# Will this change to a Trainium2 kernel pass its check?

The kernel runs 3 model parts in a row (gte, moonl, ernie) on the 8 cores of one Trainium2 chip. It is written with Tile and Bass and kept as a source tree under src/, which a build step joins into one file. The check builds it, runs it in the instruction-level simulator with the race detector on, and compares the outputs with a reference. The source before the change passes.

## The change

~~~diff
--- a/src/common/exchange.py
+++ b/src/common/exchange.py
@@ -2,7 +2,8 @@
 ARMS = 128
 SENT = 16
 FIRST_BITS = {1: 16, 2: 16, 3: 16, 4: 8, 5: 8, 6: 8, 7: 8}
-FIRST_GOT = sum(FIRST_BITS.values())
+FIRST_GOT_BY_DIE = [sum(n for r, n in FIRST_BITS.items() if r // 4 == d) for d in range(2)]
+FIRST_GOT = sum(FIRST_GOT_BY_DIE)
 GOT = 16
 def to_all(k, dst, src, arrived, sent, kind, pattern, **sizes):
     k.nc.gpsimd.remote_dma_broadcast_einops(dst, src, remote_sem=arrived, local_sem=sent, sizes=sizes or None, **{kind: pattern})
@@ -25,13 +26,16 @@
     first = PhysicalAddress.from_phys(logical_to_physical_core_id(arm.logical - arm.logical % 8))
     return first, get_dma_mask_from_physical(arm.pa.phys, first.phys)
 def to_first(k, slots, src, arrived):
+    pair = arrived if isinstance(arrived, tuple) else (arrived,)
+    gains = FIRST_GOT_BY_DIE if len(pair) > 1 else [FIRST_GOT]
     for arm in k.nc.gpsimd.switch_core_id(n=ARMS):
         r = arm.logical % 8
         if r:
             first, mask = route_to_first(arm)
             assert mask.bit_count() == FIRST_BITS[r], (arm.logical, mask)
-            k.nc.gpsimd.remote_dma(slots[r], src, remote_sem=arrived, local_sem=k.s.sent, pid=first.pnc, routing_id=first.rid, dma_engine_mask=mask)
-            k.nc.gpsimd.sem_inc(arrived, FIRST_GOT)
+            k.nc.gpsimd.remote_dma(slots[r], src, remote_sem=pair[r // 4 % len(pair)], local_sem=k.s.sent, pid=first.pnc, routing_id=first.rid, dma_engine_mask=mask)
+            for sem, n in zip(pair, gains):
+                k.nc.gpsimd.sem_inc(sem, n)
         if r == 0 or FIRST_BITS[r] < SENT:
             k.nc.gpsimd.sem_inc(k.s.sent, SENT - FIRST_BITS.get(r, 0))
 
--- a/src/common/fill.py
+++ b/src/common/fill.py
@@ -9,6 +9,8 @@
     def __call__(self, n):
         for _ in range(n):
             self.taken += next(self.steps, self) is not self
+    def beat(self, i, every):
+        self(i % every == every - 1)
     def to(self, n):
         self(n - self.taken)
     def rest(self):
--- a/src/common/sems.py
+++ b/src/common/sems.py
@@ -8,11 +8,11 @@
     "mtd", "op", "gt", "up", "ga", "hd", "dn", "pt", "su",
     "ro", "mt8", "mtp", "mtc", "lt", "la", "lx", "lz", "ltt", "rk", "rq", "qx", "lp", "kn", "ke", "qo_d", "qo_a", "ko", "rx", "y1", "y3",
     "fh", "fg", "fa", "fd", "fp", "fs", "mz",
-    "kp", "kev_a", "kev_d", "eq", "er", "erp", "es", "em", "emp", "ew", "ev", "en", "eo", "er2", "er3", "ex", "eg", "eh", "ed", "ef", "ey",
+    "kp", "kev_a", "kev_d", "ep", "er", "em", "ew", "en", "er3", "ex", "eh", "ed", "ef", "ey",
     "rwp", "rw", "rwa",
-    "hi", "xa", "xx1", "xp1_1", "xp1_2", "xp1_3", "l0", "xk", "xl", "xn", "xr", "xm", "xx2", "xp2_1", "xp2_2", "xp2_3", "l1", "xf1", "xp3_1", "xp3_2", "xp3_3", "xo", "xh", "x2A", "xf", "sent",
+    "hi", "xa", "xx1", "xp1_1", "xp1_2", "xp1_3", "l0", "xk", "xl", "xn", "xr", "xm", "xx2", "xp2_1", "xp2_2", "xp2_3", "l1", "l1b", "xf1", "xp3_1", "xp3_2", "xp3_3", "xo", "xh", "x2A", "xf", "sent",
     "s_mix", "s_x1", "s_part", "s_lat", "s_mmix", "s_h2", "s_mpart", "s_f1", "s_f2",
-    "done0", "done1", "done2",
+    "done0", "done1", "done1b", "done2",
 )
 def make(tc):
     s = SimpleNamespace(**{n: tc.alloc_semaphore(n) for n in NAMES})
--- a/src/ernie/attn.py
+++ b/src/ernie/attn.py
@@ -1,6 +1,6 @@
 from src.common.isa import ACT, ALU, AX, spread
 from src.common.stream import landed
-from src.ernie.config import COLS, NK, SCALE, SEQ, SPLIT
+from src.ernie.config import COLS, LESS, MAXIMA, MIXED, NEW_LESS, NK, SCALE, SCORES, SEQ, SPLIT, SUMS
 PARTS = ((6, 0, SPLIT), (7, SPLIT, NK - SPLIT))
 def bank(k, part):
     b, _, n = PARTS[part]
@@ -17,44 +17,46 @@
         pe.matmul(new[:, 8 * j : 8 * j + 8], e.eq6[:, 8, j : j + 1].to_broadcast([128, 128]), q, start=j == 0, stop=j == SEQ - 1)
     for part, (_, first, n) in enumerate(PARTS):
         for t in range(n):
+            k.fill(1)
             for j in range(SEQ):
                 last = pe.matmul(bank(k, part)[:, t, 8 * j : 8 * j + 8], e.kT[:, 11 * j + first + t, :], e.eq6[:, 0:8, j], start=t == 0 and j == 0, stop=t == n - 1 and j == SEQ - 1)
-        last.then_inc(s.es, 1)
+        last.then_inc(s.ep, 1)
     k.fill(6)
     pe.wait_ge(s.em, 4)
-    pe.transpose(k.bank.f32(4, 128, rows=(0, COLS)), e.m1[:], k.c.id_f[:]).then_inc(s.emp, 1)
+    pe.transpose(k.bank.f32(4, 128, rows=(0, COLS)), e.m1[:], k.c.id_f[:]).then_inc(s.ep, 1)
     k.fill(4)
     pe.wait_ge(s.em, 6)
     for part, (_, _, n) in enumerate(PARTS):
-        pe.matmul(bank(k, part), k.c.ones[:COLS, :], spread(e.dg[:], 1, n), start=False, stop=True, skip_group_check=True).then_inc(s.emp, 1)
-    pe.matmul(new, k.c.ones[:COLS, :], e.dg[:], start=False, stop=True, skip_group_check=True).then_inc(s.emp, 1)
+        pe.matmul(bank(k, part), k.c.ones[:COLS, :], spread(e.dg[:], 1, n), start=False, stop=True, skip_group_check=True).then_inc(s.ep, 1)
+    pe.matmul(new, k.c.ones[:COLS, :], e.dg[:], start=False, stop=True, skip_group_check=True).then_inc(s.ep, 1)
     k.fill(5)
     pe.wait_ge(s.ew, 2)
     for t in range(NK):
         last = pe.matmul(k.bank.f32(4, COLS), k.c.ones[:], e.pT[:, t, :], start=t == 0, stop=t == NK - 1)
-    last.then_inc(s.ev, 1)
+    last.then_inc(s.ep, 1)
     for j in range(SEQ):
+        k.fill(1)
         for t in range(NK):
             last = pe.matmul(k.bank.f32(6, COLS)[:, 8 * j : 8 * j + 8], e.vc[:, j, t, :], e.pT[:, t, 8 * j : 8 * j + 8], start=t == 0, stop=t == NK - 1)
-    last.then_inc(s.ev, 1)
-    k.fill(3)
+    last.then_inc(s.ep, 1)
+    k.fill.to(96)
 def act(k):
     act, e, s = k.nc.scalar, k.e, k.s
     for part, (_, first, n) in enumerate(PARTS):
-        act.wait_ge(s.emp, 2 + part)
+        act.wait_ge(s.ep, LESS[part])
         act.activation(e.pT[:, first : first + n, :], bank(k, part), ACT.Exp, scale=SCALE).then_inc(s.ew, 1)
-    act.wait_ge(s.emp, 4)
+    act.wait_ge(s.ep, NEW_LESS)
     act.activation(e.pn[:], k.bank.f32(5, COLS), ACT.Exp, scale=SCALE).then_inc(s.ew, 1)
 def dve(k):
     dve, e, s = k.nc.vector, k.e, k.s
     for part, dst in enumerate((e.m1, e.m2)):
-        dve.wait_ge(s.es, part + 1)
+        dve.wait_ge(s.ep, SCORES[part])
         dve.tensor_reduce(dst[:], bank(k, part).rearrange("p t c -> p c t"), axis=AX.X, op=ALU.max).then_inc(s.em, 1)
     dve.wait_ge(s.em, 1)
     dve.tensor_tensor(e.m1[:], e.m1[:], k.bank.f32(5, COLS), op=ALU.max).then_inc(s.em, 1)
     dve.wait_ge(s.em, 3)
     dve.tensor_tensor(e.m1[:], e.m1[:], e.m2[:], op=ALU.max).then_inc(s.em, 1)
-    dve.wait_ge(s.emp, 1)
+    dve.wait_ge(s.ep, MAXIMA)
     dve.tensor_reduce(e.m3[:], k.bank.f32(4, 128, rows=(0, COLS)), axis=AX.X, op=ALU.max).then_inc(s.em, 1)
     dve.wait_ge(s.em, 5)
     dve.tensor_scalar(e.dg[:], k.c.id[:COLS, :COLS], e.m3[:], -1.0, op0=ALU.mult, op1=ALU.mult).then_inc(s.em, 1)
@@ -63,11 +65,11 @@
     groups = lambda ap: ap.rearrange("p (j g) -> p j g", g=8)
     dve.wait_ge(s.ew, 3)
     dve.tensor_tensor(groups(e.pvn[:]), groups(e.pn[:]), spread(e.qk[:, 9, :], 2, 8), op=ALU.mult).then_inc(s.en, 1)
-    dve.wait_ge(s.ev, 1)
+    dve.wait_ge(s.ep, SUMS)
     dve.tensor_tensor(e.tot[:], k.bank.f32(4, COLS), e.pn[:], op=ALU.add).then_inc(s.en, 1)
     dve.wait_ge(s.en, 2)
     dve.reciprocal(e.tot[:], e.tot[:]).then_inc(s.en, 1)
-    dve.wait_ge(s.ev, 2)
+    dve.wait_ge(s.ep, MIXED)
     dve.tensor_tensor(e.pvn[:], k.bank.f32(6, COLS), e.pvn[:], op=ALU.add).then_inc(s.en, 1)
     dve.wait_ge(s.en, 4)
     dve.tensor_tensor(e.emix[:], e.pvn[:], e.tot[:], op=ALU.mult).then_inc(s.en, 1)
--- a/src/ernie/config.py
+++ b/src/ernie/config.py
@@ -4,4 +4,5 @@
 SPLIT = 6
 FT = 3
 SCALE = 0.088388348
+PROJ, SWAP, SCORES, MAXIMA, LESS, NEW_LESS, SUMS, MIXED, OUT, ROWS, TURNED, GATE, UP, DOWN, TOTAL = 1, 2, (3, 4), 5, (6, 7), 8, 9, 10, 11, 12, 13, 14, 15, 16, 17
 
--- a/src/ernie/mlp.py
+++ b/src/ernie/mlp.py
@@ -2,7 +2,7 @@
 from src.common.exchange import FIRST_GOT
 from src.common.isa import ACT, ALU
 from src.common.stream import landed
-from src.ernie.config import FT
+from src.ernie.config import DOWN, FT, GATE, TOTAL, UP
 def pe(k):
     pe, e, s = k.nc.tensor, k.e, k.s
     for name in ("ewg", "ewu", "ewd"):
@@ -13,25 +13,25 @@
         for f in range(FT):
             for t in range(8):
                 last = pe.matmul(out[:, f], w[:, t, f * 128 : f * 128 + 128], e.h2A[:, t, :], start=t == 0, stop=t == 7)
-        last.then_inc(s.eg, 1)
+        last.then_inc(s.ep, 1)
     pe.wait_ge(s.eh, 2)
     y = k.bank.f32(7, 192).rearrange("p (t n) -> p t n", t=8)
     for m in range(8):
         for f in range(FT):
             last = pe.matmul(y[:, m, :], e.ewd[:, f, m * 128 : m * 128 + 128], e.ehid[:, f, :], start=f == 0, stop=f == FT - 1)
-    last.then_inc(s.ed, 1)
+    last.then_inc(s.ep, 1)
 def act(k):
     act, e, s = k.nc.scalar, k.e, k.s
-    act.wait_ge(s.eg, 1)
+    act.wait_ge(s.ep, GATE)
     act.activation(e.eact[:], k.bank.f32(4, 72), ACT.Silu).then_inc(s.eh, 1)
-    act.wait_ge(s.ed, 1)
+    act.wait_ge(s.ep, DOWN)
     act.copy(e.epart[:], k.bank.f32(7, 192)).then_inc(s.ed, 1)
 def dve(k):
     dve, e, s = k.nc.vector, k.e, k.s
-    dve.wait_ge(s.eg, 2)
+    dve.wait_ge(s.ep, UP)
     dve.wait_ge(s.eh, 1)
     dve.tensor_tensor(e.ehid[:].rearrange("p f n -> p (f n)"), e.eact[:], k.bank.f32(5, 72), op=ALU.mult).then_inc(s.eh, 1)
-    dve.wait_ge(s.ed, 2)
+    dve.wait_ge(s.ed, 1)
     dve.tensor_copy(e.parts[:, 0, :], e.epart[:]).then_inc(s.ef, 1)
 def clear(k):
     k.nc.gpsimd.wait_ge(k.s.ko, 2)
@@ -42,7 +42,7 @@
     k.nc.gpsimd.wait_ge(k.s.ones, 7)
 def pool(k):
     e, s = k.e, k.s
-    k.nc.gpsimd.wait_ge(s.ed, 2)
+    k.nc.gpsimd.wait_ge(s.ed, 1)
     exchange.to_first(k, [e.parts[:, r, :] for r in range(8)], e.epart[:], s.xf)
 def finish_pe(k):
     pe, e, s = k.nc.tensor, k.e, k.s
@@ -50,8 +50,8 @@
     pe.wait_ge(s.xf, FIRST_GOT)
     for r in range(8):
         last = pe.matmul(k.bank.f32(6, 192), k.c.id[:], e.parts[:, r, :], start=r == 0, stop=r == 7)
-    last.then_inc(s.ey, 1)
-    pe.wait_ge(s.ey, 2)
+    last.then_inc(s.ep, 1)
+    pe.wait_ge(s.ey, 1)
     for half in range(2):
         for t in range(4):
             last = pe.transpose(k.bank.bf(4 + half, 512, rows=(0, 24))[:, t * 128 : t * 128 + 128], e.yT[:, 4 * half + t, :], k.c.id[:])
@@ -59,7 +59,7 @@
 def finish_dve(k):
     dve, e, s = k.nc.vector, k.e, k.s
     dve.wait_ge(s.x2A, FIRST_GOT)
-    dve.wait_ge(s.ey, 1)
+    dve.wait_ge(s.ep, TOTAL)
     out = e.yT[:].rearrange("p t (i r) -> p t r i", i=3)
     dve.tensor_tensor(out, k.bank.f32(6, 192).rearrange("p (t r i) -> p t r i", t=8, r=8), e.x2A[:].rearrange("p r (t i) -> p t r i", t=8), op=ALU.add).then_inc(s.ey, 1)
     dve.wait_ge(s.rwp, 4)
--- a/src/ernie/oproj.py
+++ b/src/ernie/oproj.py
@@ -4,6 +4,7 @@
 from src.common.isa import ACT, ALU, cast, spread
 from src.common.norms import act_rstd
 from src.common.stream import landed
+from src.ernie.config import OUT, ROWS, TURNED
 def out(k):
     return k.bank.f32(7, 48).rearrange("p (t n) -> p t n", t=8)
 def pe(k):
@@ -13,22 +14,22 @@
     for m in range(8):
         for g in range(8):
             last = pe.matmul(out(k)[:, m, :], e.ewo[:, g, m * 128 : m * 128 + 128], e.emix[:, g::8], start=g == 0, stop=g == 7)
-    last.then_inc(s.eo, 1)
-    k.fill(18)
+    last.then_inc(s.ep, 1)
+    k.fill(48)
     pe.wait_ge(s.nq, 6)
     for t in range(8):
         last = pe.matmul(k.bank.f32(5, 3), k.c.ones[:], e.esq2[:, t, :], start=t == 0, stop=t == 7)
     last.then_inc(s.ns, 1)
-    k.fill(6)
+    k.fill(24)
     pe.wait_ge(s.no, 7)
     for t in range(8):
         last = pe.transpose(k.bank.bf(4, 1024, rows=(0, 3))[:, t * 128 : t * 128 + 128], e.eh2[:, t, :], k.c.id[:])
-    last.then_inc(s.er2, 1)
-    k.fill.to(192)
+    last.then_inc(s.ep, 1)
+    k.fill.rest()
     pe.wait_ge(s.xh, GOT)
     for t in range(8):
         last = pe.transpose(k.bank.bf(6, 192)[:, 24 * t : 24 * t + 24], e.h2R[:, t * 128 : t * 128 + 128], k.c.id[:24, :24])
-    last.then_inc(s.er2, 1)
+    last.then_inc(s.ep, 1)
 def act(k):
     act, e, s = k.nc.scalar, k.e, k.s
     act.wait_ge(s.ex, 3)
@@ -37,7 +38,7 @@
     act_rstd(k, k.bank.f32(5, 3), 1024, k.c.eps[:, 1:2], 5, e.ers2[:])
 def dve(k):
     dve, e, s = k.nc.vector, k.e, k.s
-    dve.wait_ge(s.eo, 1)
+    dve.wait_ge(s.ep, OUT)
     dve.tensor_copy(e.xoS[:], out(k)[:, :, 3:6]).then_inc(s.ex, 1)
     dve.tensor_tensor(e.ex2[:], out(k)[:, :, 0:3], e.x6[:, 0], op=ALU.add).then_inc(s.ex, 1)
     dve.wait_ge(s.ex, 2)
@@ -51,11 +52,11 @@
     dve.tensor_tensor(e.eh2[:], e.exg2[:], spread(e.ers2[:], 1, 8), op=ALU.mult).then_inc(s.no, 1)
 def dve_rows(k):
     dve, e, s = k.nc.vector, k.e, k.s
-    dve.wait_ge(s.er2, 1)
+    dve.wait_ge(s.ep, ROWS)
     dve.tensor_copy(e.hrow[:], k.bank.bf(4, 1024, rows=(0, 3))).then_inc(s.er3, 1)
 def dve_all(k):
     dve, e, s = k.nc.vector, k.e, k.s
-    dve.wait_ge(s.er2, 2)
+    dve.wait_ge(s.ep, TURNED)
     dve.tensor_copy(e.h2A[:].rearrange("p t n -> p (t n)"), k.bank.bf(6, 192)).then_inc(s.er3, 1)
 def pool(k):
     pool, e, s = k.nc.gpsimd, k.e, k.s
--- a/src/ernie/qkv.py
+++ b/src/ernie/qkv.py
@@ -2,6 +2,7 @@
 from src.common.isa import ACT, ALU, cast, spread
 from src.common.norms import act_rstd
 from src.common.stream import landed
+from src.ernie.config import PROJ, SWAP
 def act(k):
     act, e, s = k.nc.scalar, k.e, k.s
     act.wait_ge(s.y3, 1)
@@ -23,10 +24,11 @@
         w, first = ((e.ewq, 128 * j), (e.ewk, 0), (e.ewv, 0))[max(0, j - 7)]
         for t in range(8):
             last = pe.matmul(ps[:, j], w[:, t, first : first + 128], e.eh6[:, :, t, :], start=t == 0, stop=t == 7)
-    last.then_inc(s.eq, 1)
+            k.fill.beat(t, 5)
+    last.then_inc(s.ep, 1)
     k.fill(3)
     pe.wait_ge(s.er, 1)
-    pe.matmul(k.bank.f32(5, 54), k.c.swap_f[:], e.qk[:, 0:9].rearrange("p j n -> p (j n)"), start=True, stop=True).then_inc(s.erp, 1)
+    pe.matmul(k.bank.f32(5, 54), k.c.swap_f[:], e.qk[:, 0:9].rearrange("p j n -> p (j n)"), start=True, stop=True).then_inc(s.ep, 1)
     k.fill(2)
 def dve(k):
     dve, e, s = k.nc.vector, k.e, k.s
@@ -35,11 +37,11 @@
     dve.wait_ge(s.ng, 5)
     dve.wait_ge(s.nr, 5)
     dve.tensor_tensor(e.eh6[:], e.exg[:], spread(e.ers[:].rearrange("p (s n) -> p s n", s=2), 2, 8), op=ALU.mult).then_inc(s.no, 1)
-    dve.wait_ge(s.eq, 1)
+    dve.wait_ge(s.ep, PROJ)
     dve.tensor_copy(e.qk[:].rearrange("p j n -> p (j n)"), k.bank.f32(4, 60)).then_inc(s.er, 1)
     dve.wait_ge(s.er, 1)
     dve.tensor_scalar(e.et[:], e.qk[:, 0:9], k.c.ecs[:, 0:1], None, op0=ALU.mult).then_inc(s.er, 1)
     dve.wait_ge(s.er, 2)
-    dve.wait_ge(s.erp, 1)
+    dve.wait_ge(s.ep, SWAP)
     dve.scalar_tensor_tensor(e.eq6[:].rearrange("p j n -> p (j n)"), k.bank.f32(5, 54), k.c.ecs[:, 1:2], e.et[:].rearrange("p j n -> p (j n)"), op0=ALU.mult, op1=ALU.add).then_inc(s.er, 1)
 
--- a/src/moonl/first.py
+++ b/src/moonl/first.py
@@ -45,6 +45,7 @@
     for f in range(len(HIDDEN)):
         for i in range(8):
             last = pe.matmul(out[:, i], m.mwd[:, f, i * 128 : i * 128 + 128], m.fhid[:, f, :], start=f == 0 and i == 0, stop=f == len(HIDDEN) - 1 and i == 7)
+        k.fill(1)
     last.then_inc(s.fd, 1)
     k.fill(24)
 def act(k):
--- a/src/moonl/plan.py
+++ b/src/moonl/plan.py
@@ -1,6 +1,6 @@
 from src.common.arena import ACTS, ACTS_END, END, KB, LAND, LAND_END, W1, W2, W3, stack
 from src.common.isa import BF, F32, P
-KEEP = stack(LAND + 16 * KB, LAND_END, ("land1", (64, 8, 1024), BF), ("latA", (P, 8, 2, 64), BF), ("krA", (96, 8, 64), BF), ("qA", (96, 8, 128), BF))
+KEEP = stack(LAND + 16 * KB, LAND_END, ("land1", (64, 4, 1024), BF), ("land1b", (64, 4, 1024), BF), ("latA", (P, 8, 2, 64), BF), ("krA", (96, 8, 64), BF), ("qA", (96, 8, 128), BF))
 MLP = {**stack(W1, W2, ("mwd", (P, 6, 1024), BF)), **stack(W2, W3, ("mwg", (P, 8, 704), BF), ("mwu", (P, 8, 704), BF))}
 OUT = stack(W3 + 34 * KB, END, ("mwo", (P, 8, 1024), BF))
 IN = stack(W3, W3 + 34 * KB, ("wq9", (P, 9, 12, 128), BF), ("wkv", (P, 8, 288), BF), ("lift", (P, 2, 2, 128), BF), ("tab", (64, 2, 16), BF), ("tab8", (64, 2, 8, 16), BF))
--- a/src/moonl/rows.py
+++ b/src/moonl/rows.py
@@ -1,4 +1,7 @@
 from src.common import exchange
+from src.common.exchange import FIRST_GOT_BY_DIE
+def landing(k, r):
+    return (k.m.land1, k.m.land1b)[r // 4][:, r % 4, :]
 def half(k, x):
     return k.bank.bf(2 + x, 512, rows=(0, 64))
 def pe(k):
@@ -19,9 +22,15 @@
     dve, m, s = k.nc.vector, k.m, k.s
     dve.wait_ge(s.rw, 3)
     dve.wait_ge(s.rwa, 1)
-    dve.tensor_copy(m.land1[:, 0, :], m.mrows[:]).then_inc(s.rw, 1)
+    dve.tensor_copy(landing(k, 0), m.mrows[:]).then_inc(s.rw, 1)
 def pool(k):
     k.nc.gpsimd.wait_ge(k.s.rw, 3)
     k.nc.gpsimd.wait_ge(k.s.rwa, 1)
-    exchange.to_first(k, [k.m.land1[:, r, :] for r in range(8)], k.m.mrows[:], k.s.l1)
+    exchange.to_first(k, [landing(k, r) for r in range(8)], k.m.mrows[:], (k.s.l1, k.s.l1b))
+def pool_done(k):
+    pool, s = k.nc.gpsimd, k.s
+    pool.wait_ge(s.rw, 4)
+    for arrived, n, done in ((s.l1, FIRST_GOT_BY_DIE[0], s.done1), (s.l1b, FIRST_GOT_BY_DIE[1], s.done1b)):
+        pool.wait_ge(arrived, n)
+        pool.sem_inc(done, 1)
 
--- a/src/schedule.py
+++ b/src/schedule.py
@@ -38,9 +38,8 @@
     items += [gate(s.s_lat, 4 * SENT), gate(s.mz, 1)] + m_loads.down_w(k) + e_loads.key_value_w(k)
     items += [gate(s.kev_a, 8), gate(s.kev_d, 9)] + e_loads.queries(k)
     items += [gate(s.s_mmix, SENT)] + values
-    out = e_loads.out_w(k)
-    items += [gate(s.s_f1, 3 * SENT), gate(s.s_h2, 3 * SENT)] + out[:2]
-    items += [gate(s.s_f2, 4 * SENT)] + out[2:] + e_loads.gate_w(k) + e_loads.down_w(k) + e_loads.up_w(k)
+    items += [gate(s.s_f2, 4 * SENT)] + e_loads.out_w(k)
+    items += e_loads.gate_w(k) + e_loads.up_w(k) + e_loads.down_w(k)
     return items
 def sp(k):
     nc, s = k.nc, k.s
@@ -78,13 +77,10 @@
     m_oproj.pool(k)
     m_first.pool(k)
     e_oproj.pool(k)
-    m_mlp.pool(k, (0, 1))
+    m_mlp.pool(k, (0, 1, 2))
     e_mlp.pool(k)
-    m_mlp.pool(k, (2,))
     m_rows.pool(k)
-    nc.gpsimd.wait_ge(s.rw, 4)
-    nc.gpsimd.wait_ge(s.l1, FIRST_GOT)
-    nc.gpsimd.sem_inc(s.done1, 1)
+    m_rows.pool_done(k)
     for sem, sends in ((s.s_mpart, 3), (s.s_f1, 3), (s.s_f2, 4), (s.sent, 7)):
         nc.gpsimd.wait_ge(sem, sends * SENT)
 def pe(k):
@@ -117,7 +113,6 @@
     e_attn.pe(k)
     e_oproj.pe(k)
     e_mlp.pe(k)
-    k.fill.rest()
     m_rows.pe(k)
     e_mlp.finish_pe(k)
 def act(k):
@@ -139,12 +134,10 @@
     e_qkv.act(k)
     m_mlp.act_up(k, (0,))
     e_attn.act(k)
-    m_mlp.act_up(k, (1,))
+    m_mlp.act_up(k, (1, 2))
     e_oproj.act(k)
-    m_mlp.act_up(k, (2,), back=False)
-    m_mlp.act_parts(k, (0, 1))
+    m_mlp.act_parts(k, (0, 1, 2))
     e_mlp.act(k)
-    m_mlp.act_parts(k, (2,))
     m_rows.act(k)
     e_mlp.finish_act(k)
 def dve(k):
@@ -167,10 +160,9 @@
     e_attn.dve(k)
     m_mlp.dve_up(k, (0,))
     e_attn.dve_mix(k)
+    m_mlp.dve_up(k, (1, 2))
     e_oproj.dve(k)
-    m_mlp.dve_up(k, (1,))
     e_oproj.dve_rows(k)
-    m_mlp.dve_up(k, (2,))
     e_oproj.dve_all(k)
     e_mlp.dve(k)
     m_mlp.dve_sum(k, (0, 1, 2))
@@ -185,15 +177,18 @@
     s = k.s
     k.ga, k.ma = g_attn.describe(k), m_attn.describe(k)
     placed = [t[:] for part in (k.c, k.g, k.m, k.e) for t in vars(part).values()] + [k.bank.all[:]]
-    rows = {s.done0: k.g.land0[:], s.done1: k.m.land1[:]}
+    rows = {s.done0: k.g.land0[:], s.done1: k.m.land1[:], s.done1b: k.m.land1b[:]}
     done = {(sem, 1): [t] for sem, t in rows.items()} | {(s.done2, 2): [t for t in placed if all(t.tensor.name != r.tensor.name for r in rows.values())]}
     with tc.tile_critical(name="layers", done=done):
         for program in (sp, pool, pe, act, dve):
             program(k)
     out = outs[0][:, :].rearrange("(j r) d -> j r d", r=8)
+    out1 = outs[1][:, :].rearrange("(i r) d -> i r d", r=8)
     with tc.If(k.pid == 0):
-        nc.sync.dma_start(out[16:80], k.g.land0[0:64])
-        nc.sync.dma_start(out[0:16], k.g.land0[64:80])
-        nc.sync.dma_start(outs[1][:, :].rearrange("(i r) d -> i r d", r=8), k.m.land1[:])
+        for r in range(8):
+            nc.sync.dma_start(out[16:80, r], k.g.land0[0:64, r])
+            nc.sync.dma_start(out[0:16, r], k.g.land0[64:80, r])
+        for r in range(8):
+            nc.sync.dma_start(out1[:, r], m_rows.landing(k, r))
     nc.scalar.dma_start(outs[2][:, :], k.e.erows[:])
 
~~~

## Review

The diff reorders calls in src/schedule.py: m_mlp.pool, act_up, act_parts, dve_up, and the sp gates for out_w, gate_w, up_w and down_w. In which order do the sp gates and the pool calls stand around those hunks before the change?

~~~text
$ cat -n src/schedule.py | sed -n '22,101p'
22	from src.moonl import inp as m_inp
23	from src.moonl import lift as m_lift
24	from src.moonl import loads as m_loads
25	from src.moonl import mlp as m_mlp
26	from src.moonl import oproj as m_oproj
27	from src.moonl import plan as m_plan
28	from src.moonl import proj as m_proj
29	from src.moonl import reorder as m_reorder
30	from src.moonl import rows as m_rows
31	def loads(k):
32	    s, gate = k.s, stream.gate
33	    values = e_loads.values(k)
34	    items = g_loads.own(k) + g_loads.up_w(k) + g_loads.down_w(k) + m_loads.queries(k)
35	    items += [gate(s.s_mix, 2 * SENT)] + m_loads.latent(k)
36	    items += [gate(s.s_x1, 3 * SENT)] + m_loads.out_w(k) + m_loads.gate_up_w(k)
37	    items += [gate(s.s_part, 3 * SENT), gate(s.dn, 4)] + e_loads.keys(k)
38	    items += [gate(s.s_lat, 4 * SENT), gate(s.mz, 1)] + m_loads.down_w(k) + e_loads.key_value_w(k)
39	    items += [gate(s.kev_a, 8), gate(s.kev_d, 9)] + e_loads.queries(k)
40	    items += [gate(s.s_mmix, SENT)] + values
41	    out = e_loads.out_w(k)
42	    items += [gate(s.s_f1, 3 * SENT), gate(s.s_h2, 3 * SENT)] + out[:2]
43	    items += [gate(s.s_f2, 4 * SENT)] + out[2:] + e_loads.gate_w(k) + e_loads.down_w(k) + e_loads.up_w(k)
44	    return items
45	def sp(k):
46	    nc, s = k.nc, k.s
47	    first = g_loads.inputs(k) + g_loads.out_w(k) + g_loads.gate_w(k)
48	    stream.issue(k, first, window=sems.RING)
49	    k.pid = nc.sync.partition_id()
50	    rest = loads(k)
51	    k.at = stream.places(first + rest)
52	    stream.issue(k, rest, len(first))
53	    nc.sync.wait_ge(s.rw, 2)
54	    nc.sync.wait_ge(s.l0, FIRST_GOT)
55	    nc.sync.nop().then_inc(s.done0, 1)
56	def pool(k):
57	    nc, s = k.nc, k.s
58	    consts.pool(k)
59	    g_qkv.pool_fill(k)
60	    g_qkv.pool(k, k.g.wkh, k.g.wk, "wk")
61	    g_turn.pool(k)
62	    g_qkv.pool(k, k.g.wqh, k.g.wq, "wq")
63	    exchange.hello(k)
64	    consts.pool_loads(k)
65	    attention.pool(k, k.ga)
66	    g_attn.pool(k)
67	    g_oproj.pool(k)
68	    m_reorder.pool(k)
69	    m_first.pool_clear(k)
70	    g_mlp.pool(k)
71	    m_inp.pool(k)
72	    m_proj.pool(k)
73	    m_lift.pool(k)
74	    g_rows.pool(k)
75	    attention.pool(k, k.ma)
76	    e_mlp.clear(k)
77	    m_attn.pool(k)
78	    m_oproj.pool(k)
79	    m_first.pool(k)
80	    e_oproj.pool(k)
81	    m_mlp.pool(k, (0, 1))
82	    e_mlp.pool(k)
83	    m_mlp.pool(k, (2,))
84	    m_rows.pool(k)
85	    nc.gpsimd.wait_ge(s.rw, 4)
86	    nc.gpsimd.wait_ge(s.l1, FIRST_GOT)
87	    nc.gpsimd.sem_inc(s.done1, 1)
88	    for sem, sends in ((s.s_mpart, 3), (s.s_f1, 3), (s.s_f2, 4), (s.sent, 7)):
89	        nc.gpsimd.wait_ge(sem, sends * SENT)
90	def pe(k):
91	    k.pid_pe = k.nc.tensor.partition_id()
92	    k.nc.tensor.wait_ge(k.s.ones, 1)
93	    warm.keep(k, 6, 7)
94	    g_turn.pe(k, (0, 1, 2))
95	    g_turn.pe_biases(k)
96	    g_qkv.pe(k, 0)
97	    g_turn.pe(k, (3, 4))
98	    g_turn.pe_tables(k)
99	    g_qkv.pe(k, 1)
100	    g_qkv.pe(k, 2)
101	    g_qkv.pe_values(k)
~~~

The lines show src/schedule.py lines 41 to 43 gating out_w by s_f1, s_h2 and s_f2, and pool line 83 holding m_mlp.pool for part 2 behind e_mlp.pool. The rest of that file decides the PE, Activation and vector orders. In which order do pe, act and dve stand around m_mlp, e_attn, e_oproj and e_mlp?

~~~text
$ cat -n src/schedule.py | sed -n '102,181p'
102	    g_attn.pe(k, k.ga)
103	    g_turn.pe_own(k)
104	    params.pe(k)
105	    g_oproj.pe(k)
106	    g_mlp.pe(k)
107	    m_inp.pe(k)
108	    m_proj.pe(k)
109	    g_rows.pe(k)
110	    e_keys.pe(k)
111	    m_lift.pe(k)
112	    m_attn.pe(k, k.ma)
113	    m_oproj.pe(k)
114	    k.fill.give(m_mlp.steps(k))
115	    m_first.pe(k)
116	    e_qkv.pe(k)
117	    e_attn.pe(k)
118	    e_oproj.pe(k)
119	    e_mlp.pe(k)
120	    k.fill.rest()
121	    m_rows.pe(k)
122	    e_mlp.finish_pe(k)
123	def act(k):
124	    consts.act_loads(k)
125	    k.nc.scalar.preload_act_table_set("natural_log_exp_and_others")
126	    g_turn.act(k)
127	    g_qkv.act(k)
128	    attention.act(k, k.ga)
129	    g_turn.act_own(k)
130	    g_oproj.act(k)
131	    g_mlp.act(k)
132	    m_inp.act(k)
133	    m_proj.act(k)
134	    e_keys.act(k)
135	    m_lift.act(k)
136	    attention.act(k, k.ma)
137	    m_oproj.act(k)
138	    m_first.act(k)
139	    e_qkv.act(k)
140	    m_mlp.act_up(k, (0,))
141	    e_attn.act(k)
142	    m_mlp.act_up(k, (1,))
143	    e_oproj.act(k)
144	    m_mlp.act_up(k, (2,), back=False)
145	    m_mlp.act_parts(k, (0, 1))
146	    e_mlp.act(k)
147	    m_mlp.act_parts(k, (2,))
148	    m_rows.act(k)
149	    e_mlp.finish_act(k)
150	def dve(k):
151	    k.pid_dve = k.nc.vector.partition_id()
152	    g_turn.dve(k)
153	    g_qkv.dve(k)
154	    attention.dve(k, k.ga)
155	    params.dve(k)
156	    g_oproj.dve(k)
157	    g_mlp.dve(k)
158	    m_inp.dve(k)
159	    m_proj.dve(k)
160	    g_rows.dve(k)
161	    e_keys.dve(k)
162	    m_lift.dve(k)
163	    attention.dve(k, k.ma)
164	    m_oproj.dve(k)
165	    m_first.dve(k)
166	    e_qkv.dve(k)
167	    e_attn.dve(k)
168	    m_mlp.dve_up(k, (0,))
169	    e_attn.dve_mix(k)
170	    e_oproj.dve(k)
171	    m_mlp.dve_up(k, (1,))
172	    e_oproj.dve_rows(k)
173	    m_mlp.dve_up(k, (2,))
174	    e_oproj.dve_all(k)
175	    e_mlp.dve(k)
176	    m_mlp.dve_sum(k, (0, 1, 2))
177	    m_mlp.dve_last(k)
178	    m_rows.dve(k)
179	    m_rows.dve_land(k)
180	    e_mlp.finish_dve(k)
181	def run(tc, ins, outs):
~~~

The lines show k.fill.give(m_mlp.steps(k)) at src/schedule.py line 114 and the orders of act (139 to 149) and dve (166 to 180); the change puts m_mlp up parts 1 and 2 before e_oproj on both. The hazards are the fill count against act_up, dve_up and s_f2, the dropped gates s_f1 and s_h2, the ep and xf counts and the l1 split. Which steps does m_mlp give, and what do they wait on?

~~~text
$ cat -n src/moonl/mlp.py | sed -n '1,70p'
1	from src.common import exchange, mlp, norms
2	from src.common.exchange import GOT
3	from src.common.isa import ALU
4	from src.moonl.config import CFG
5	G0, D0, P0 = 6, 4, 3
6	def steps(k):
7	    pe, m, s = k.nc.tensor, k.m, k.s
8	    pe.wait_ge(s.no, 5)
9	    pe.wait_ge(s.xx2, 3 * GOT)
10	    for g in range(len(CFG.GROUPS)):
11	        yield from mlp.up_steps(k, CFG, m.h2[:], m.mwg, m.mwu, g, G0)
12	    yield from mlp.down_steps(k, CFG, m.mhid, m.mwd, G0)
13	def act_up(k, groups, back=True):
14	    k.nc.scalar.preload_act_table(CFG.FUNC)
15	    for g in groups:
16	        mlp.up_act(k, CFG, k.m.mact, g, G0)
17	    if back:
18	        k.nc.scalar.preload_act_table_set(norms.TABLES)
19	def act_parts(k, runs):
20	    for j in runs:
21	        mlp.part_act(k, CFG, k.m.mpart, j, D0)
22	def dve_up(k, groups):
23	    for g in groups:
24	        mlp.up_dve(k, CFG, k.m.mact, k.m.mhid, g, G0)
25	def dve_sum(k, runs):
26	    m, s = k.m, k.s
27	    mlp.sum_dve(k, CFG, m.x2[:].rearrange("p t n -> p (t n)"), m.mrecv, m.mu[:], (s.xp2_1, s.xp2_2, s.xp2_3), 3, runs)
28	def dve_last(k):
29	    dve, m, s = k.nc.vector, k.m, k.s
30	    dve.wait_ge(s.su, 6)
31	    dve.wait_ge(s.dn, D0 + 4)
32	    dve.tensor_tensor(m.y1T[:].rearrange("p t n -> p (t n)"), mlp.out(k, CFG, 0), m.mu[:], op=ALU.add).then_inc(s.y1, 1)
33	def pool(k, runs):
34	    m, s = k.m, k.s
35	    for j in runs:
36	        x = CFG.ORDER[j]
37	        k.nc.gpsimd.wait_ge(s.pt, P0 + j + 1)
38	        exchange.to_die(k, [(x, m.mrecv[:, x - 1], m.mpart[:, x - 1], (s.xp2_1, s.xp2_2, s.xp2_3)[x - 1])], s.s_mpart)
~~~

src/schedule.py line 114 hands steps to k.fill, and the diff edits src/common/exchange.py and fill.py. The steps and the parts may rest on shared code in src/common/mlp.py, in the same folder as those. Does that file hold the shared steps, and which semaphores and banks do they use?

~~~text
$ cat -n src/common/mlp.py | sed -n '1,60p'
1	from src.common.isa import ALU
2	SLOTS = 4
3	def bank(k, cfg, b, j):
4	    n = SLOTS * cfg.TOK
5	    return k.bank.f32(b, n, at=j * n)
6	def whole(k, cfg, b, g):
7	    return k.bank.f32(b, len(cfg.GROUPS[g]) * SLOTS * cfg.TOK)
8	def out(k, cfg, slot):
9	    return k.bank.f32(cfg.DOWN + slot, cfg.KT * cfg.TOK)
10	def up_steps(k, cfg, xp, wg, wu, g, g0):
11	    pe, s = k.nc.tensor, k.s
12	    if g >= 2:
13	        pe.wait_ge(s.hd, g0 + g - 1)
14	    for w, b, sem in ((wg, g % 2, s.gt), (wu, 2 + g % 2, s.up)):
15	        for j, f in enumerate(cfg.GROUPS[g]):
16	            first = cfg.TILES[f]
17	            dst = bank(k, cfg, b, j).rearrange("p (s n) -> p s n", s=SLOTS)
18	            for t in range(cfg.KT):
19	                last = pe.matmul(dst, w[:, t, first : first + 128], xp[:, :, t, :], start=t == 0, stop=t == cfg.KT - 1)
20	                if t == cfg.KT - 1 and f == cfg.GROUPS[g][-1]:
21	                    last.then_inc(sem, 1)
22	                yield
23	def up_act(k, cfg, buf, g, g0):
24	    act, s = k.nc.scalar, k.s
25	    src = whole(k, cfg, g % 2, g)
26	    act.wait_ge(s.gt, g0 + g + 1)
27	    if g >= 2:
28	        act.wait_ge(s.hd, g0 + g - 1)
29	    act.activation(buf[:, g % 2, : src.shape[1]], src, cfg.FUNC).then_inc(s.ga, 1)
30	def up_dve(k, cfg, buf, hid, g, g0):
31	    dve, s = k.nc.vector, k.s
32	    src, tiles = whole(k, cfg, 2 + g % 2, g), cfg.GROUPS[g]
33	    dve.wait_ge(s.up, g0 + g + 1)
34	    dve.wait_ge(s.ga, g0 + g + 1)
35	    dst = hid[:, tiles[0] : tiles[-1] + 1, :].rearrange("p m n -> p (m n)")
36	    dve.tensor_tensor(dst, buf[:, g % 2, : src.shape[1]], src, op=ALU.mult).then_inc(s.hd, 1)
37	def down_steps(k, cfg, hid, wd, g0):
38	    pe, s = k.nc.tensor, k.s
39	    for slot in cfg.ORDER:
40	        ps = out(k, cfg, slot)
41	        for g, tiles in enumerate(cfg.GROUPS):
42	            if slot == cfg.ORDER[0]:
43	                pe.wait_ge(s.hd, g0 + (max(g + 1, len(cfg.GROUPS) - 1) if cfg.DOWN < 4 else g + 1))
44	            for f in tiles:
45	                for m in range(cfg.KT):
46	                    last = pe.matmul(ps[:, m * cfg.TOK : (m + 1) * cfg.TOK], wd[:, f, m * 128 : (m + 1) * 128], hid[:, f, slot * cfg.TOK : (slot + 1) * cfg.TOK],
47	                                     start=f == 0 and m == 0, stop=f == len(cfg.TILES) - 1 and m == cfg.KT - 1)
48	                    if f == len(cfg.TILES) - 1 and m == cfg.KT - 1:
49	                        last.then_inc(s.dn, 1)
50	                    yield
51	def part_act(k, cfg, part, j, d0):
52	    act, s = k.nc.scalar, k.s
53	    x = cfg.ORDER[j]
54	    act.wait_ge(s.dn, d0 + j + 1)
55	    act.copy(part[:, x - 1], out(k, cfg, x)).then_inc(s.pt, 1)
56	def sum_dve(k, cfg, x, recv, u, arrived, u0, runs=range(SLOTS - 1)):
57	    dve, s = k.nc.vector, k.s
58	    for j in runs:
59	        slot = cfg.ORDER[j]
60	        dve.wait_ge(arrived[slot - 1], 16)
~~~

The lines answer: up_steps yields one matmul a step in src/common/mlp.py lines 10 to 22, and src/moonl/mlp.py lines 8 and 9 wait on no 5 and xx2 before the first. The diff now takes steps inside m_first.pe. What stands before that loop, which banks does src/moonl/first.py write, and does anything it produces feed no 5 or xx2?

~~~text
$ cat -n src/moonl/first.py | sed -n '1,80p'
1	from src.common import exchange
2	from src.common.exchange import GOT
3	from src.common.isa import ALU, BF, spread
4	from src.common.norms import TABLES
5	from src.common.stream import landed
6	from src.moonl.config import CFG, FIRST, HIDDEN
7	SLOT = (1, 0, 2, 3)
8	OWN = SLOT.index(0)
9	N = 8 * FIRST
10	COLS = len(SLOT) * FIRST
11	def normed(k):
12	    return k.m.hF[:, :, 0 : N // 2].bitcast(BF).rearrange("p b (t n) -> p b t n", t=8)
13	def residual(k):
14	    return k.m.hF[:, :, N // 2 : N // 2 + N]
15	def down(k):
16	    return k.bank.f32(6, 8 * COLS).rearrange("p (m b n) -> p b m n", m=8, b=len(SLOT))
17	def columns(ap):
18	    return ap.rearrange("p (t n) -> p t n", t=8)
19	def dve_copy(k):
20	    k.nc.vector.tensor_copy(columns(residual(k)[:, OWN]), k.m.x2[:, :, 0:FIRST]).then_inc(k.s.fh, 1)
21	def dve_norm(k):
22	    m, s = k.m, k.s
23	    k.nc.vector.tensor_tensor(normed(k)[:, OWN], m.xg2[:, :, 0:FIRST], spread(m.rs2[:, 0:FIRST], 1, 8), op=ALU.mult).then_inc(s.fh, 1)
24	def pool_send(k):
25	    m, s = k.m, k.s
26	    k.nc.gpsimd.wait_ge(s.fh, 2)
27	    exchange.to_die(k, [(x, m.hF[:, SLOT.index(x)], m.hF[:, OWN], s.xf1) for x in range(1, 4)], s.s_f1)
28	def pool_clear(k):
29	    k.nc.gpsimd.wait_ge(k.s.op, 1)
30	    k.nc.gpsimd.memset(k.m.mwd[:, 5], 0.0).then_inc(k.s.mz, 1)
31	def pe(k):
32	    pe, m, s = k.nc.tensor, k.m, k.s
33	    for name in ("mwg", "mwu", "mwd"):
34	        landed(k, pe, name)
35	    pe.wait_ge(s.fh, 2)
36	    pe.wait_ge(s.xf1, 3 * GOT)
37	    for w, b in ((m.mwg, 4), (m.mwu, 5)):
38	        out = k.bank.f32(b, len(HIDDEN) * COLS).rearrange("p (f b n) -> p f b n", f=len(HIDDEN), b=len(SLOT))
39	        for f, first in enumerate(HIDDEN):
40	            for t in range(8):
41	                last = pe.matmul(out[:, f], w[:, t, first : first + 128], normed(k)[:, :, t, :], start=t == 0, stop=t == 7)
42	        last.then_inc(s.fg, 1)
43	    pe.wait_ge(s.fa, 2)
44	    out = k.bank.f32(6, 8 * COLS).rearrange("p (m c) -> p m c", m=8)
45	    for f in range(len(HIDDEN)):
46	        for i in range(8):
47	            last = pe.matmul(out[:, i], m.mwd[:, f, i * 128 : i * 128 + 128], m.fhid[:, f, :], start=f == 0 and i == 0, stop=f == len(HIDDEN) - 1 and i == 7)
48	    last.then_inc(s.fd, 1)
49	    k.fill(24)
50	def act(k):
51	    act, m, s = k.nc.scalar, k.m, k.s
52	    act.preload_act_table(CFG.FUNC)
53	    act.wait_ge(s.fg, 1)
54	    act.activation(m.fact[:], k.bank.f32(4, len(HIDDEN) * COLS), CFG.FUNC).then_inc(s.fa, 1)
55	    act.preload_act_table_set(TABLES)
56	def dve(k):
57	    dve, m, s = k.nc.vector, k.m, k.s
58	    dve.wait_ge(s.fg, 2)
59	    dve.wait_ge(s.fa, 1)
60	    dve.tensor_tensor(m.fhid[:].rearrange("p f c -> p (f c)"), m.fact[:], k.bank.f32(5, len(HIDDEN) * COLS), op=ALU.mult).then_inc(s.fa, 1)
61	    dve.wait_ge(s.fd, 1)
62	    dve.tensor_copy(m.fpart[:].rearrange("p b (m n) -> p b m n", m=8), down(k)).then_inc(s.fp, 1)
63	    for j, x in enumerate((0, 1)):
64	        b = SLOT.index(x)
65	        dve.tensor_tensor(columns(m.fu[:, j]), columns(residual(k)[:, b]), down(k)[:, b], op=ALU.add).then_inc(s.fs, 1)
66	    flat = lambda ap: ap.rearrange("p j n -> p (j n)")
67	    for x in range(1, 4):
68	        dve.wait_ge(s.fs, x + 1)
69	        dve.wait_ge((s.xp3_1, s.xp3_2, s.xp3_3)[x - 1], 2 * GOT if x == 3 else GOT)
70	        out = k.e.x6[:].rearrange("p j t n -> p (j t n)") if x == 3 else flat(m.fu[:])
71	        dve.tensor_tensor(out, flat(m.fu[:]), flat(m.frecv[:, x - 1]), op=ALU.add).then_inc(s.y3 if x == 3 else s.fs, 1)
72	def pool(k):
73	    m, s = k.m, k.s
74	    k.nc.gpsimd.wait_ge(s.fp, 1)
75	    two, three = SLOT.index(2), SLOT.index(3)
76	    exchange.to_die(k, [(1, m.frecv[:, 0], m.fpart[:, 0:2], s.xp3_1), (2, m.frecv[:, 1], m.fpart[:, two : three + 1], s.xp3_2),
77	                        (3, m.frecv[:, 2, 0], m.fpart[:, three], s.xp3_3), (3, m.frecv[:, 2, 1], m.fpart[:, two], s.xp3_3)], s.s_f2)
~~~

The lines answer: m_first writes banks 4 to 6 and waits on fh, xf1 and fa before the new fill, and produces neither no nor xx2 there. Its send of hF counts s_f1 (line 27), fpart counts s_f2. The change drops the s_f1 and s_h2 gates ahead of out_w. In which address ranges do hF and the ernie weights lie?

~~~text
$ grep -rnE 'stack\(|KB|"(hF|h2|fpart|ewo|ewg|ewu|ewd)"|s\.s_h2|s\.s_f1|GROUPS *=|ORDER *=|HIDDEN *=|DOWN *=|TILES *=' src
src/gte/config.py:5:HIDDEN = [128 * f for f in range(6)]
src/gte/config.py:6:GROUPS = [(f,) for f in range(6)]
src/gte/config.py:9:TILES = ((0, 1, 2), (3, 4), (5, 6, 7))
src/gte/config.py:10:CFG = SimpleNamespace(KT=KT, TOK=TOK, TILES=HIDDEN, GROUPS=GROUPS, FUNC=FUNC, DOWN=4, ORDER=(1, 2, 3, 0))
src/gte/plan.py:1:from src.common.arena import ACTS, ACTS_END, KB, LAND, W0, W1, W2, W3, stack
src/gte/plan.py:3:KEEP = stack(LAND, LAND + 16 * KB, ("land0", (80, 8, 768), BF), ("recv", (40, 8, 192), BF))
src/gte/plan.py:4:MLP = stack(W0, W1, ("wg", (P, 6, 768), BF), ("wu", (P, 6, 768), BF), ("wd", (P, 6, 768), BF))
src/gte/plan.py:5:WO = stack(W1, W2, ("woA", (P, 4, 768), BF), ("woB", (P, 2, 768), BF))
src/gte/plan.py:6:IN = stack(
src/gte/plan.py:11:ATT = stack(
src/gte/plan.py:16:OWN = stack(ACTS_END - 3 * KB, ACTS_END, ("xo", (80, 768), BF), ("xoT", (P, 6, 80), BF))
src/gte/plan.py:17:ACT = stack(
src/gte/plan.py:18:    ACTS + 1920, ACTS_END - 3 * KB,
src/gte/loads.py:3:ORDER = (1, 2, 3, 4, 0)
src/ernie/mlp.py:8:    for name in ("ewg", "ewu", "ewd"):
src/ernie/plan.py:1:from src.common.arena import ACTS_END, END, KB, W0, W1, W2, W3, stack
src/ernie/plan.py:5:KEEP = {**stack(LATER, LATER + 2 * KB, ("h2R", (24, 1024), BF)), **stack(LATER + 2 * KB, LATER + 5 * KB, ("parts", (P, 8, 192), BF)), **stack(LATER + 5 * KB, LATER + 6 * KB, ("x2A", (P, 8, 24), F32))}
src/ernie/plan.py:6:KEYS = stack(W0, W1, ("kc", (P, 6, 11, 128), BF))
src/ernie/plan.py:7:QUERIES = stack(W0, W0 + 22 * KB, ("ewq", (P, 8, 1024), BF), ("ewu", (P, 8, 384), BF))
src/ernie/plan.py:8:GATE = stack(W0 + 22 * KB, W1, ("ewg", (P, 8, 384), BF))
src/ernie/plan.py:9:CACHE = stack(W3, W3 + 34 * KB, ("kT", (P, 66, 128), BF), ("vc", (P, 6, 11, 128), BF))
src/ernie/plan.py:10:SMALL = stack(W2 + 22 * KB, W3, ("ewk", (P, 8, 128), BF), ("ewv", (P, 8, 128), BF), ("ewd", (P, 3, 1024), BF), ("hrow", (3, 1024), BF))
src/ernie/plan.py:11:OUT = stack(W3 + 34 * KB, END, ("ewo", (P, 8, 1024), BF))
src/ernie/plan.py:12:PARTNER = stack(moonl.BASE, moonl.ACT["x2"][0], ("x6", (P, 2, 8, 3), BF), ("xoR", (P, 8, 3), F32))
src/ernie/plan.py:13:ACTS = stack(
src/ernie/plan.py:20:ROWS = stack(moonl.ACT["mhid"][0], moonl.ACT["mpart"][0], ("erows", (24, 1024), BF))
src/ernie/loads.py:15:    return pieces("ewd", k.e.ewd[:], by_row(k, "ernie_w_down"), 3)
src/ernie/loads.py:19:    return pieces("ewo", k.e.ewo[:], by_row(k, "ernie_w_o"), 2)
src/ernie/loads.py:21:    return pieces("ewg", k.e.ewg[:], by_row(k, "ernie_w_gate"), 4)
src/ernie/loads.py:23:    return pieces("ewu", k.e.ewu[:], by_row(k, "ernie_w_up"), 4)
src/ernie/oproj.py:11:    landed(k, pe, "ewo")
src/ernie/keys.py:2:GROUPS = [list(range(g, min(g + 4, 66))) for g in range(0, 66, 4)]
src/moonl/first.py:27:    exchange.to_die(k, [(x, m.hF[:, SLOT.index(x)], m.hF[:, OWN], s.xf1) for x in range(1, 4)], s.s_f1)
src/moonl/config.py:4:HIDDEN = [128 * f for f in range(5)] + [576]
src/moonl/config.py:5:GROUPS = [(0, 1), (2, 3), (4, 5)]
src/moonl/config.py:10:CFG = SimpleNamespace(KT=KT, TOK=TOK, TILES=HIDDEN, GROUPS=GROUPS, FUNC=FUNC, DOWN=0, ORDER=(1, 3, 2, 0))
src/moonl/plan.py:1:from src.common.arena import ACTS, ACTS_END, END, KB, LAND, LAND_END, W1, W2, W3, stack
src/moonl/plan.py:3:KEEP = stack(LAND + 16 * KB, LAND_END, ("land1", (64, 8, 1024), BF), ("latA", (P, 8, 2, 64), BF), ("krA", (96, 8, 64), BF), ("qA", (96, 8, 128), BF))
src/moonl/plan.py:4:MLP = {**stack(W1, W2, ("mwd", (P, 6, 1024), BF)), **stack(W2, W3, ("mwg", (P, 8, 704), BF), ("mwu", (P, 8, 704), BF))}
src/moonl/plan.py:5:OUT = stack(W3 + 34 * KB, END, ("mwo", (P, 8, 1024), BF))
(58 lines in all)
~~~

The lines answer: three groups of two tiles, 2*2*8 = 32 steps each at KT 8 (likely; KT unread), ewo shares W3 + 34 KB with mwo, and hF lies in a cut line. Group 2 waits on hd, which dve_up raises only after e_attn.dve. How many steps precede MAXIMA, and do retired semaphores keep another reader?

~~~text
$ grep -rnE 'k\.fill|NK *=|NK,|SPLIT *=|SEQ *=|KT,? *[A-Z, ]*=|s\.(ed|ey|eg|eq|es|emp|ev|eo|er2|erp)\b|\.land1\b|RING *=' src
src/gte/config.py:3:KT = 6
src/gte/config.py:10:CFG = SimpleNamespace(KT=KT, TOK=TOK, TILES=HIDDEN, GROUPS=GROUPS, FUNC=FUNC, DOWN=4, ORDER=(1, 2, 3, 0))
src/ernie/config.py:1:GROUP, SEQ = 8, 6
src/ernie/config.py:3:NK = 11
src/ernie/config.py:4:SPLIT = 6
src/ernie/mlp.py:16:        last.then_inc(s.eg, 1)
src/ernie/mlp.py:22:    last.then_inc(s.ed, 1)
src/ernie/mlp.py:25:    act.wait_ge(s.eg, 1)
src/ernie/mlp.py:27:    act.wait_ge(s.ed, 1)
src/ernie/mlp.py:28:    act.copy(e.epart[:], k.bank.f32(7, 192)).then_inc(s.ed, 1)
src/ernie/mlp.py:31:    dve.wait_ge(s.eg, 2)
src/ernie/mlp.py:34:    dve.wait_ge(s.ed, 2)
src/ernie/mlp.py:45:    k.nc.gpsimd.wait_ge(s.ed, 2)
src/ernie/mlp.py:53:    last.then_inc(s.ey, 1)
src/ernie/mlp.py:54:    pe.wait_ge(s.ey, 2)
src/ernie/mlp.py:62:    dve.wait_ge(s.ey, 1)
src/ernie/mlp.py:64:    dve.tensor_tensor(out, k.bank.f32(6, 192).rearrange("p (t r i) -> p t r i", t=8, r=8), e.x2A[:].rearrange("p r (t i) -> p t r i", t=8), op=ALU.add).then_inc(s.ey, 1)
src/ernie/attn.py:3:from src.ernie.config import COLS, NK, SCALE, SEQ, SPLIT
src/ernie/attn.py:22:        last.then_inc(s.es, 1)
src/ernie/attn.py:23:    k.fill(6)
src/ernie/attn.py:25:    pe.transpose(k.bank.f32(4, 128, rows=(0, COLS)), e.m1[:], k.c.id_f[:]).then_inc(s.emp, 1)
src/ernie/attn.py:26:    k.fill(4)
src/ernie/attn.py:29:        pe.matmul(bank(k, part), k.c.ones[:COLS, :], spread(e.dg[:], 1, n), start=False, stop=True, skip_group_check=True).then_inc(s.emp, 1)
src/ernie/attn.py:30:    pe.matmul(new, k.c.ones[:COLS, :], e.dg[:], start=False, stop=True, skip_group_check=True).then_inc(s.emp, 1)
src/ernie/attn.py:31:    k.fill(5)
src/ernie/attn.py:35:    last.then_inc(s.ev, 1)
src/ernie/attn.py:39:    last.then_inc(s.ev, 1)
src/ernie/attn.py:40:    k.fill(3)
src/ernie/attn.py:44:        act.wait_ge(s.emp, 2 + part)
src/ernie/attn.py:46:    act.wait_ge(s.emp, 4)
src/ernie/attn.py:51:        dve.wait_ge(s.es, part + 1)
src/ernie/attn.py:57:    dve.wait_ge(s.emp, 1)
src/ernie/attn.py:66:    dve.wait_ge(s.ev, 1)
src/ernie/attn.py:70:    dve.wait_ge(s.ev, 2)
src/ernie/qkv.py:17:    k.fill(6)
src/ernie/qkv.py:26:    last.then_inc(s.eq, 1)
src/ernie/qkv.py:27:    k.fill(3)
src/ernie/qkv.py:29:    pe.matmul(k.bank.f32(5, 54), k.c.swap_f[:], e.qk[:, 0:9].rearrange("p j n -> p (j n)"), start=True, stop=True).then_inc(s.erp, 1)
src/ernie/qkv.py:30:    k.fill(2)
src/ernie/qkv.py:38:    dve.wait_ge(s.eq, 1)
(61 lines in all)
~~~

The grep answers half: src/ernie/qkv.py line 17 has a fill of 6, and SEQ 6, NK 11, SPLIT 6. The readers shown of the retired semaphores, and of ed and ey, which stay with lower counts, are those in the diff, though 61 lines were cut to 40. Tally needs the loop bounds: is line 17 unconditional, and how many times do the outer loop and the beat at t = 4 run?

~~~text
$ cat -n src/ernie/qkv.py | sed -n '11,47p'
11	def pe(k):
12	    pe, e, s = k.nc.tensor, k.e, k.s
13	    pe.wait_ge(s.nq, 5)
14	    for t in range(8):
15	        last = pe.matmul(k.bank.f32(7, 6).rearrange("p (s n) -> p s n", s=2), k.c.ones[:], e.esq[:, :, t, :], start=t == 0, stop=t == 7)
16	    last.then_inc(s.ns, 1)
17	    k.fill(6)
18	    for name in ("ewk", "ewv", "ewq"):
19	        landed(k, pe, name)
20	    pe.wait_ge(s.no, 6)
21	    ps = k.bank.f32(4, 60).rearrange("p (j s n) -> p j s n", j=10, s=2)
22	    for j in range(10):
23	        w, first = ((e.ewq, 128 * j), (e.ewk, 0), (e.ewv, 0))[max(0, j - 7)]
24	        for t in range(8):
25	            last = pe.matmul(ps[:, j], w[:, t, first : first + 128], e.eh6[:, :, t, :], start=t == 0, stop=t == 7)
26	    last.then_inc(s.eq, 1)
27	    k.fill(3)
28	    pe.wait_ge(s.er, 1)
29	    pe.matmul(k.bank.f32(5, 54), k.c.swap_f[:], e.qk[:, 0:9].rearrange("p j n -> p (j n)"), start=True, stop=True).then_inc(s.erp, 1)
30	    k.fill(2)
31	def dve(k):
32	    dve, e, s = k.nc.vector, k.e, k.s
33	    dve.wait_ge(s.y3, 1)
34	    dve.tensor_tensor(e.exg[:], e.x6[:], spread(cast(col(k, "ernie_g_a"), 3), 1, 2), op=ALU.mult).then_inc(s.ng, 1)
35	    dve.wait_ge(s.ng, 5)
36	    dve.wait_ge(s.nr, 5)
37	    dve.tensor_tensor(e.eh6[:], e.exg[:], spread(e.ers[:].rearrange("p (s n) -> p s n", s=2), 2, 8), op=ALU.mult).then_inc(s.no, 1)
38	    dve.wait_ge(s.eq, 1)
39	    dve.tensor_copy(e.qk[:].rearrange("p j n -> p (j n)"), k.bank.f32(4, 60)).then_inc(s.er, 1)
40	    dve.wait_ge(s.er, 1)
41	    dve.tensor_scalar(e.et[:], e.qk[:, 0:9], k.c.ecs[:, 0:1], None, op0=ALU.mult).then_inc(s.er, 1)
42	    dve.wait_ge(s.er, 2)
43	    dve.wait_ge(s.erp, 1)
44	    dve.scalar_tensor_tensor(e.eq6[:].rearrange("p j n -> p (j n)"), k.bank.f32(5, 54), k.c.ecs[:, 1:2], e.et[:].rearrange("p j n -> p (j n)"), op0=ALU.mult, op1=ALU.add).then_inc(s.er, 1)
~~~

The lines answer: line 17 is unconditional; ten j pass the beat at t = 4, so src/ernie/qkv.py takes 6 + 10 + 3 + 2 = 21 steps, after 24 + 6 = 30 in first.py. What does src/ernie/attn.py hold ahead of the MAXIMA transpose, and which waits on that transpose must the vector engine pass before dve ends?

~~~text
$ cat -n src/ernie/attn.py | sed -n '1,65p'
1	from src.common.isa import ACT, ALU, AX, spread
2	from src.common.stream import landed
3	from src.ernie.config import COLS, NK, SCALE, SEQ, SPLIT
4	PARTS = ((6, 0, SPLIT), (7, SPLIT, NK - SPLIT))
5	def bank(k, part):
6	    b, _, n = PARTS[part]
7	    return k.bank.f32(b, COLS * n).rearrange("p (t c) -> p t c", c=COLS)
8	def pe(k):
9	    pe, e, s = k.nc.tensor, k.e, k.s
10	    landed(k, pe, "vc")
11	    pe.wait_ge(s.er, 3)
12	    pe.wait_ge(s.kev_d, 9)
13	    pe.wait_ge(s.kev_a, 8)
14	    new = k.bank.f32(5, COLS)
15	    for j in range(SEQ):
16	        q = e.eq6[:, 0:8, j]
17	        pe.matmul(new[:, 8 * j : 8 * j + 8], e.eq6[:, 8, j : j + 1].to_broadcast([128, 128]), q, start=j == 0, stop=j == SEQ - 1)
18	    for part, (_, first, n) in enumerate(PARTS):
19	        for t in range(n):
20	            for j in range(SEQ):
21	                last = pe.matmul(bank(k, part)[:, t, 8 * j : 8 * j + 8], e.kT[:, 11 * j + first + t, :], e.eq6[:, 0:8, j], start=t == 0 and j == 0, stop=t == n - 1 and j == SEQ - 1)
22	        last.then_inc(s.es, 1)
23	    k.fill(6)
24	    pe.wait_ge(s.em, 4)
25	    pe.transpose(k.bank.f32(4, 128, rows=(0, COLS)), e.m1[:], k.c.id_f[:]).then_inc(s.emp, 1)
26	    k.fill(4)
27	    pe.wait_ge(s.em, 6)
28	    for part, (_, _, n) in enumerate(PARTS):
29	        pe.matmul(bank(k, part), k.c.ones[:COLS, :], spread(e.dg[:], 1, n), start=False, stop=True, skip_group_check=True).then_inc(s.emp, 1)
30	    pe.matmul(new, k.c.ones[:COLS, :], e.dg[:], start=False, stop=True, skip_group_check=True).then_inc(s.emp, 1)
31	    k.fill(5)
32	    pe.wait_ge(s.ew, 2)
33	    for t in range(NK):
34	        last = pe.matmul(k.bank.f32(4, COLS), k.c.ones[:], e.pT[:, t, :], start=t == 0, stop=t == NK - 1)
35	    last.then_inc(s.ev, 1)
36	    for j in range(SEQ):
37	        for t in range(NK):
38	            last = pe.matmul(k.bank.f32(6, COLS)[:, 8 * j : 8 * j + 8], e.vc[:, j, t, :], e.pT[:, t, 8 * j : 8 * j + 8], start=t == 0, stop=t == NK - 1)
39	    last.then_inc(s.ev, 1)
40	    k.fill(3)
41	def act(k):
42	    act, e, s = k.nc.scalar, k.e, k.s
43	    for part, (_, first, n) in enumerate(PARTS):
44	        act.wait_ge(s.emp, 2 + part)
45	        act.activation(e.pT[:, first : first + n, :], bank(k, part), ACT.Exp, scale=SCALE).then_inc(s.ew, 1)
46	    act.wait_ge(s.emp, 4)
47	    act.activation(e.pn[:], k.bank.f32(5, COLS), ACT.Exp, scale=SCALE).then_inc(s.ew, 1)
48	def dve(k):
49	    dve, e, s = k.nc.vector, k.e, k.s
50	    for part, dst in enumerate((e.m1, e.m2)):
51	        dve.wait_ge(s.es, part + 1)
52	        dve.tensor_reduce(dst[:], bank(k, part).rearrange("p t c -> p c t"), axis=AX.X, op=ALU.max).then_inc(s.em, 1)
53	    dve.wait_ge(s.em, 1)
54	    dve.tensor_tensor(e.m1[:], e.m1[:], k.bank.f32(5, COLS), op=ALU.max).then_inc(s.em, 1)
55	    dve.wait_ge(s.em, 3)
56	    dve.tensor_tensor(e.m1[:], e.m1[:], e.m2[:], op=ALU.max).then_inc(s.em, 1)
57	    dve.wait_ge(s.emp, 1)
58	    dve.tensor_reduce(e.m3[:], k.bank.f32(4, 128, rows=(0, COLS)), axis=AX.X, op=ALU.max).then_inc(s.em, 1)
59	    dve.wait_ge(s.em, 5)
60	    dve.tensor_scalar(e.dg[:], k.c.id[:COLS, :COLS], e.m3[:], -1.0, op0=ALU.mult, op1=ALU.mult).then_inc(s.em, 1)
61	def dve_mix(k):
62	    dve, e, s = k.nc.vector, k.e, k.s
63	    groups = lambda ap: ap.rearrange("p (j g) -> p j g", g=8)
64	    dve.wait_ge(s.ew, 3)
65	    dve.tensor_tensor(groups(e.pvn[:]), groups(e.pn[:]), spread(e.qk[:, 9, :], 2, 8), op=ALU.mult).then_inc(s.en, 1)
~~~

The lines answer: attn adds 11 and 6 ahead of MAXIMA, making 30 + 21 + 17 = 68, and dve line 57 must pass that transpose before src/schedule.py line 168 starts dve_up. Step 65 would be the first of group 2 if KT is 8. Do moonl's KT and the users of s.hd bear that out?

~~~text
$ grep -rnE 's\.hd\b|mlp\.up_dve|KT *=|KT\b.*= *[0-9]|fill\.give|mlp\.up_steps|^ *(TOK|KT|FIRST)' src
src/gte/config.py:3:KT = 6
src/gte/config.py:4:TOK = 80
src/gte/config.py:10:CFG = SimpleNamespace(KT=KT, TOK=TOK, TILES=HIDDEN, GROUPS=GROUPS, FUNC=FUNC, DOWN=4, ORDER=(1, 2, 3, 0))
src/gte/mlp.py:18:        fill.run(mlp.up_steps(k, CFG, g.x1T[:], g.wg, g.wu, j, 0))
src/gte/mlp.py:34:        mlp.up_dve(k, CFG, g.act, g.hid, j, 0)
src/moonl/config.py:3:KT, TOK = 8, 64
src/moonl/config.py:6:FIRST = 3
src/moonl/config.py:10:CFG = SimpleNamespace(KT=KT, TOK=TOK, TILES=HIDDEN, GROUPS=GROUPS, FUNC=FUNC, DOWN=0, ORDER=(1, 3, 2, 0))
src/moonl/mlp.py:11:        yield from mlp.up_steps(k, CFG, m.h2[:], m.mwg, m.mwu, g, G0)
src/moonl/mlp.py:24:        mlp.up_dve(k, CFG, k.m.mact, k.m.mhid, g, G0)
src/moonl/plan.py:22:FIRST = stack(ATT["mix"][0] + KB, ACTS_END, ("hF", (P, 4, 36), F32), ("frecv", (P, 3, 2, 24), BF), ("fact", (P, 72), F32), ("fhid", (P, 6, 12), BF), ("fpart", (P, 4, 24), BF), ("fu", (P, 2, 24), F32))
src/moonl/plan.py:23:FIRST_END = FIRST["fu"][0] + 192
src/schedule.py:114:    k.fill.give(m_mlp.steps(k))
src/common/mlp.py:13:        pe.wait_ge(s.hd, g0 + g - 1)
src/common/mlp.py:28:        act.wait_ge(s.hd, g0 + g - 1)
src/common/mlp.py:36:    dve.tensor_tensor(dst, buf[:, g % 2, : src.shape[1]], src, op=ALU.mult).then_inc(s.hd, 1)
src/common/mlp.py:43:                pe.wait_ge(s.hd, g0 + (max(g + 1, len(cfg.GROUPS) - 1) if cfg.DOWN < 4 else g + 1))
src/common/exchange.py:4:FIRST_BITS = {1: 16, 2: 16, 3: 16, 4: 8, 5: 8, 6: 8, 7: 8}
src/common/exchange.py:5:FIRST_GOT = sum(FIRST_BITS.values())
~~~

The lines answer: moonl KT is 8, so groups 0 and 1 take 64 steps; line 36 of src/common/mlp.py raises hd, and gte has six one-tile groups before it. hF lies below ACTS_END, so it is not in the OUT stack by name. Does src/common/fill.py issue exactly n steps a call, with no skipping or holding back at a wait?

~~~text
$ cat -n src/common/fill.py | sed -n '1,25p'
1	def run(steps):
2	    for _ in steps:
3	        pass
4	class Fill:
5	    def __init__(self):
6	        self.give(iter(()))
7	    def give(self, steps):
8	        self.steps, self.taken = steps, 0
9	    def __call__(self, n):
10	        for _ in range(n):
11	            self.taken += next(self.steps, self) is not self
12	    def to(self, n):
13	        self(n - self.taken)
14	    def rest(self):
15	        run(self.steps)
~~~

The lines answer: src/common/fill.py lines 9 to 11 advance the steps n times while steps remain, with no holding back at a wait. The tally of 68 steps ahead of MAXIMA therefore stands, and step 65 carries the hd wait. Does the check on the changed kernel stop in a cycle of waits between PE and the vector engine?

## Verdict

1. The change adds fills: 6 in m_first, 10 in e_qkv (t = 4 of ten j), 11 in e_attn's score loops.
2. Moonl up steps are 2*2*8 = 32 a group (src/common/mlp.py 14 to 22), so step 65 opens group 2 and waits hd >= 6 + 2 - 1 = 7 (line 13). The six gte groups raise hd to 6; the seventh comes from m_mlp.dve_up of group 0.
3. Before, steps ahead of the MAXIMA transpose were 24 + 6 + 3 + 2 + 6 = 41, inside group 1. Now they are 41 + 6 + 10 + 11 = 68; fill.py lines 9 to 11 issue all of them.
4. After the scores 62 are taken, so the third step of k.fill(6) (src/ernie/attn.py 23) stops PE at hd 7, before the transpose on line 25. The vector engine waits for that transpose on line 57, inside e_attn.dve, which src/schedule.py puts at 167, ahead of dve_up at 168. Each waits on the other: a deadlock.
5. The ep numbers follow PE order from 1 to 17. l1 gets 48 and l1b 32, matching pool_done. hF lies below ACTS_END and ewo in the OUT stack, so dropping the s_f1 gate likely opens nothing. Still open: the address of h2 against the dropped s_h2 gate, and the ring order of the up_w and down_w swap. Neither outweighs step 4.

Forecast: deadlock.

## The check

~~~text
tile_stack_gte_moonl_ernie.py: 45 modules, 1890 lines
E   concourse.bass_interp.DeadlockException: Deadlock detected!
Core 2 deadlocked waiting for Sem184 (ex), sem=0 is_ge 1 in I-4050
Core 2 deadlocked waiting for Sem244 (DMAHW0_88), sem=0 is_ge 16 in I-9316:  SP EventSemaphore wait:S[DMAHW0_88]>=16  update:S[DMAHW0_88]+=48 layer=timed_kernel
Core 2 deadlocked waiting for Sem178 (ep), sem=4 is_ge 6 in I-8718
Core 2 deadlocked waiting for Sem143 (hd), sem=6 is_ge 7 in I-7998
Core 2 deadlocked waiting for Sem178 (ep), sem=4 is_ge 5 in I-9037
(cores stuck: [0, 1, 2, 3, 4, 5, 6, 7]; every core's waits and its program are in check.log)
1 failed
~~~

## Finding the cause

The check answers yes: hd stands at 6 with a wait for 7, and ep at 4 with waits for 5 and 6, as steps 62 to 65 of the tally imply. Which instructions hold the waits for hd >= 7 and ep >= 5 on core 2?

~~~text
$ grep -rnE 'Core 2 .*(hd|ep|ex)\)|I-(7998|9037|8718)\b' check.log
17: Core 2 deadlocked waiting for Sem184 (ex), sem=0 is_ge 1 in instruction I-4050
19: Core 2 deadlocked waiting for Sem178 (ep), sem=4 is_ge 6 in instruction I-8718
20: Core 2 deadlocked waiting for Sem143 (hd), sem=6 is_ge 7 in instruction I-7998
21: Core 2 deadlocked waiting for Sem178 (ep), sem=4 is_ge 5 in instruction I-9037
8434: Core 6 deadlocked waiting for Sem178 (ep), sem=4 is_ge 6 in instruction I-8718
8435: Core 6 deadlocked waiting for Sem143 (hd), sem=6 is_ge 7 in instruction I-7998
8436: Core 6 deadlocked waiting for Sem178 (ep), sem=4 is_ge 5 in instruction I-9037
8896: Core 0 deadlocked waiting for Sem178 (ep), sem=4 is_ge 6 in instruction I-8718
8897: Core 0 deadlocked waiting for Sem143 (hd), sem=6 is_ge 7 in instruction I-7998
8898: Core 0 deadlocked waiting for Sem178 (ep), sem=4 is_ge 5 in instruction I-9037
9627: Core 5 deadlocked waiting for Sem178 (ep), sem=4 is_ge 6 in instruction I-8718
9628: Core 5 deadlocked waiting for Sem143 (hd), sem=6 is_ge 7 in instruction I-7998
9629: Core 5 deadlocked waiting for Sem178 (ep), sem=4 is_ge 5 in instruction I-9037
13344: Core 7 deadlocked waiting for Sem178 (ep), sem=4 is_ge 6 in instruction I-8718
13345: Core 7 deadlocked waiting for Sem143 (hd), sem=6 is_ge 7 in instruction I-7998
13346: Core 7 deadlocked waiting for Sem178 (ep), sem=4 is_ge 5 in instruction I-9037
13670: Core 4 deadlocked waiting for Sem178 (ep), sem=4 is_ge 6 in instruction I-8718
13671: Core 4 deadlocked waiting for Sem143 (hd), sem=6 is_ge 7 in instruction I-7998
13672: Core 4 deadlocked waiting for Sem178 (ep), sem=4 is_ge 5 in instruction I-9037
15778: Core 1 deadlocked waiting for Sem178 (ep), sem=4 is_ge 6 in instruction I-8718
15779: Core 1 deadlocked waiting for Sem143 (hd), sem=6 is_ge 7 in instruction I-7998
15780: Core 1 deadlocked waiting for Sem178 (ep), sem=4 is_ge 5 in instruction I-9037
15835: Core 3 deadlocked waiting for Sem178 (ep), sem=4 is_ge 6 in instruction I-8718
15836: Core 3 deadlocked waiting for Sem143 (hd), sem=6 is_ge 7 in instruction I-7998
15837: Core 3 deadlocked waiting for Sem178 (ep), sem=4 is_ge 5 in instruction I-9037
(49 lines in all)
~~~

The log shows that I-7998 waits hd >= 7 and I-9037 waits ep >= 5. Does the kernel pass once the two fills around the MAXIMA transpose are cut so that 64 steps precede the LESS matmuls?

On all eight cores PE stands at a group 2 up matmul (I-7998, hd >= 7, hd = 6) and DVE at the m3 reduce (I-9037, ep >= 5, ep = 4). The change's new fills in first.py (6), qkv.py (10) and the score loops of attn.py (11) bring the steps taken to 30 + 21 + 11 = 62 after the scores. The following k.fill(6) in src/ernie/attn.py thus reaches step 65, the first of group 2, which waits in src/common/mlp.py line 13 for m_mlp.dve_up of group 0. DVE runs that only after e_attn.dve, which needs the MAXIMA transpose behind the fill on PE. ACT, at ep >= 6 for Exp, waits behind the same cycle. Taking 1 + 1 steps there holds the total at 64 until the LESS matmuls.

~~~diff
--- a/src/ernie/attn.py
+++ b/src/ernie/attn.py
@@ -21,10 +21,10 @@
             for j in range(SEQ):
                 last = pe.matmul(bank(k, part)[:, t, 8 * j : 8 * j + 8], e.kT[:, 11 * j + first + t, :], e.eq6[:, 0:8, j], start=t == 0 and j == 0, stop=t == n - 1 and j == SEQ - 1)
         last.then_inc(s.ep, 1)
-    k.fill(6)
+    k.fill(1)
     pe.wait_ge(s.em, 4)
     pe.transpose(k.bank.f32(4, 128, rows=(0, COLS)), e.m1[:], k.c.id_f[:]).then_inc(s.ep, 1)
-    k.fill(4)
+    k.fill(1)
     pe.wait_ge(s.em, 6)
     for part, (_, _, n) in enumerate(PARTS):
         pe.matmul(bank(k, part), k.c.ones[:COLS, :], spread(e.dg[:], 1, n), start=False, stop=True, skip_group_check=True).then_inc(s.ep, 1)
~~~

The check likely passes. Step 65 now falls in the k.fill(5) after the LESS and NEW_LESS matmuls, when DVE can finish e_attn.dve and run dve_up of group 0. k.fill.to(96) still completes the up steps. The h2 address and the load ring remain unread risks.

~~~text
tile_stack_gte_moonl_ernie.py: 45 modules, 1890 lines
E   concourse.bass_interp.WorkerRaceCondition: Worker process crashed during simulation: 2 (exit code 1), 3 (exit code 1), 4 (exit code 1), 5 (exit code 1), 6 (exit code 1), 7 (exit code 1), 8 (exit code 1)
E   Worker 2 raised bass_rust.SemaphoreRace: Pool (I-9484) clears semaphore 224:s_h2 from 48 to 0 but is not ordered after these increments of it, which may then land after it:
E     Pool (I-2913) (incremented it to 16)
E     Pool (I-2914) (incremented it to 32)
E     Pool (I-2915) (incremented it to 48)
E   (The other workers' errors are in this exception's `raised`, and on stderr.)
1 failed
~~~

The output answers that the deadlock is gone, and names a SemaphoreRace: Pool clears s_h2 from 48 to 0 without an order after three increments. The change dropped gate(s.s_h2, 3 * SENT) from src/schedule.py. Which lines of src still raise or wait on s_h2 and the other send semaphores?

~~~text
$ grep -rnE 's_h2|s_f1|s_f2|s_mpart|s_mmix|s_lat\b' src
src/moonl/proj.py:70:    exchange.to_all(k, m.krA[64:96], m.krT[64:96, :], s.xk, s.s_lat, "repeat", "R p f -> S p R f")
src/moonl/proj.py:72:    exchange.to_all(k, m.latA[:].rearrange("p r t n -> p r (t n)"), m.latT[:].rearrange("p t n -> p (t n)"), s.xl, s.s_lat, "repeat", "R p f -> S p R f")
src/moonl/proj.py:74:    exchange.to_all(k, m.qA[0:64], m.qn[:], s.xn, s.s_lat, "rearrange", "R (h d) S n -> S d R (h n)", h=2)
src/moonl/proj.py:76:    exchange.to_all(k, m.qA[64:96], m.qr[:].rearrange("p x h n -> p x (h n)"), s.xr, s.s_lat, "rearrange", "R (S d) x c -> S (x d) R c", d=16)
src/moonl/first.py:27:    exchange.to_die(k, [(x, m.hF[:, SLOT.index(x)], m.hF[:, OWN], s.xf1) for x in range(1, 4)], s.s_f1)
src/moonl/first.py:78:                        (3, m.frecv[:, 2, 0], m.fpart[:, three], s.xp3_3), (3, m.frecv[:, 2, 1], m.fpart[:, two], s.xp3_3)], s.s_f2)
src/moonl/mlp.py:38:        exchange.to_die(k, [(x, m.mrecv[:, x - 1], m.mpart[:, x - 1], (s.xp2_1, s.xp2_2, s.xp2_3)[x - 1])], s.s_mpart)
src/moonl/attn.py:46:    k.nc.gpsimd.wait_ge(k.s.s_lat, 4 * SENT)
src/moonl/attn.py:48:    exchange.to_all(k, m.mixR[:], m.mix[:], k.s.xm, k.s.s_mmix, "rearrange", "R (S i) b n -> S (b i) R n", i=16)
src/moonl/oproj.py:51:    exchange.to_die(k, [(x, k.m.h2[:, x], k.m.h2[:, 0], k.s.xx2) for x in range(1, 4)], k.s.s_h2)
src/schedule.py:38:    items += [gate(s.s_lat, 4 * SENT), gate(s.mz, 1)] + m_loads.down_w(k) + e_loads.key_value_w(k)
src/schedule.py:40:    items += [gate(s.s_mmix, SENT)] + values
src/schedule.py:41:    items += [gate(s.s_f2, 4 * SENT)] + e_loads.out_w(k)
src/schedule.py:84:    for sem, sends in ((s.s_mpart, 3), (s.s_f1, 3), (s.s_f2, 4), (s.sent, 7)):
src/common/sems.py:14:    "s_mix", "s_x1", "s_part", "s_lat", "s_mmix", "s_h2", "s_mpart", "s_f1", "s_f2",
~~~

The lines answer: src/moonl/oproj.py line 51 raises s_h2 with three sends of h2, and no line of src waits on it now. The clear lost its order. Where does h2 lie in src/moonl/plan.py, and does a later tile share its bytes?

~~~text
$ cat -n src/moonl/plan.py | sed -n '1,50p'
1	from src.common.arena import ACTS, ACTS_END, END, KB, LAND, LAND_END, W1, W2, W3, stack
2	from src.common.isa import BF, F32, P
3	KEEP = stack(LAND + 16 * KB, LAND_END, ("land1", (64, 4, 1024), BF), ("land1b", (64, 4, 1024), BF), ("latA", (P, 8, 2, 64), BF), ("krA", (96, 8, 64), BF), ("qA", (96, 8, 128), BF))
4	MLP = {**stack(W1, W2, ("mwd", (P, 6, 1024), BF)), **stack(W2, W3, ("mwg", (P, 8, 704), BF), ("mwu", (P, 8, 704), BF))}
5	OUT = stack(W3 + 34 * KB, END, ("mwo", (P, 8, 1024), BF))
6	IN = stack(W3, W3 + 34 * KB, ("wq9", (P, 9, 12, 128), BF), ("wkv", (P, 8, 288), BF), ("lift", (P, 2, 2, 128), BF), ("tab", (64, 2, 16), BF), ("tab8", (64, 2, 8, 16), BF))
7	BASE = ACTS + 1920 + 960 + 1536
8	ATT = stack(
9	    BASE, ACTS_END,
10	    ("msq", (P, 6, 64), BF), ("mxg", (P, 8, 64), F32), ("mrs", (P, 64), F32), ("h", (P, 8, 64), BF), ("csT", (P, 2, 64), BF), ("qn", (P, 8, 64), BF), ("qr", (P, 2, 2, 64), BF),
11	    ("mt", (P, 4, 2, 64), F32), ("kt", (64, 4, 16), F32), ("ss", (64, 1), F32), ("junk", (64, 256), BF), ("lat", (64, 256), BF), ("kr", (64, 32), BF), ("latT", (P, 2, 64), BF),
12	    ("krT", (96, 64), BF), ("latP", (P, 2, 512), BF), ("mq", (P, 2, 512), BF), ("mk", (P, 2, 512), BF), ("mv", (P, 4, 2, 65), BF), ("mpT", (P, 2, 4, 512), BF),
13	    ("mdiag", (P, 8, 128), BF), ("mmx", (P, 8), F32), ("mrc", (P, 2, 4), F32), ("mix", (P, 4, 128), BF),
14	)
15	ACT = stack(
16	    BASE, ACTS_END,
17	    ("mixR", (64, 8, 128), BF), ("x2", (P, 8, 64), F32), ("xg2", (P, 8, 64), F32), ("rs2", (P, 64), F32), ("h2", (P, 4, 8, 64), BF),
18	    ("mact", (P, 2, 512), F32), ("mhid", (P, 6, 256), BF), ("mpart", (P, 3, 512), BF), ("mrecv", (P, 3, 512), BF), ("y1T", (P, 8, 64), BF),
19	)
20	LATE = {**stack(ACT["xg2"][0], ACT["rs2"][0], ("mu", (P, 512), F32)), **stack(ACT["mact"][0], ACT["mhid"][0], ("mrows", (64, 1024), BF)),
21	        **stack(ACT["mpart"][0], ACT["mrecv"][0], ("sq2", (P, 8, 64), BF)), **stack(ACT["mrecv"][0], ACT["y1T"][0], ("mixT", (P, 8, 64), BF))}
22	FIRST = stack(ATT["mix"][0] + KB, ACTS_END, ("hF", (P, 4, 36), F32), ("frecv", (P, 3, 2, 24), BF), ("fact", (P, 72), F32), ("fhid", (P, 6, 12), BF), ("fpart", (P, 4, 24), BF), ("fu", (P, 2, 24), F32))
23	FIRST_END = FIRST["fu"][0] + 192
24	PLAN = {**KEEP, **MLP, **OUT, **IN, **ATT, **ACT, **LATE, **FIRST}
~~~

The lines answer within moonl: h2 sits between rs2 and mact in ACT, and none of the LATE tiles shares h2. FIRST lies behind the mix tile of ATT. Do ernie's ACTS or PARTNER tiles in src/ernie/plan.py reach h2, hF or fpart?

~~~text
$ cat -n src/ernie/plan.py | sed -n '1,26p'
1	from src.common.arena import ACTS_END, END, KB, W0, W1, W2, W3, stack
2	from src.common.isa import BF, F32, P
3	from src.moonl import plan as moonl
4	LATER = moonl.KEEP["latA"][0]
5	KEEP = {**stack(LATER, LATER + 2 * KB, ("h2R", (24, 1024), BF)), **stack(LATER + 2 * KB, LATER + 5 * KB, ("parts", (P, 8, 192), BF)), **stack(LATER + 5 * KB, LATER + 6 * KB, ("x2A", (P, 8, 24), F32))}
6	KEYS = stack(W0, W1, ("kc", (P, 6, 11, 128), BF))
7	QUERIES = stack(W0, W0 + 22 * KB, ("ewq", (P, 8, 1024), BF), ("ewu", (P, 8, 384), BF))
8	GATE = stack(W0 + 22 * KB, W1, ("ewg", (P, 8, 384), BF))
9	CACHE = stack(W3, W3 + 34 * KB, ("kT", (P, 66, 128), BF), ("vc", (P, 6, 11, 128), BF))
10	SMALL = stack(W2 + 22 * KB, W3, ("ewk", (P, 8, 128), BF), ("ewv", (P, 8, 128), BF), ("ewd", (P, 3, 1024), BF), ("hrow", (3, 1024), BF))
11	OUT = stack(W3 + 34 * KB, END, ("ewo", (P, 8, 1024), BF))
12	PARTNER = stack(moonl.BASE, moonl.ACT["x2"][0], ("x6", (P, 2, 8, 3), BF), ("xoR", (P, 8, 3), F32))
13	ACTS = stack(
14	    moonl.FIRST_END, ACTS_END,
15	    ("esq", (P, 2, 8, 3), BF), ("exg", (P, 2, 8, 3), F32), ("ers", (P, 6), F32), ("eh6", (P, 2, 8, 3), BF), ("qk", (P, 10, 6), F32), ("et", (P, 9, 6), F32), ("eq6", (P, 9, 6), BF),
16	    ("m1", (P, 48), F32), ("m2", (P, 48), F32), ("m3", (48, 1), F32), ("dg", (48, 48), BF), ("pT", (P, 11, 48), BF), ("pn", (P, 48), F32), ("pvn", (P, 48), F32), ("tot", (P, 48), F32),
17	    ("emix", (P, 48), BF), ("xoS", (P, 8, 3), F32), ("ex2", (P, 8, 3), F32), ("esq2", (P, 8, 3), BF), ("exg2", (P, 8, 3), F32), ("ers2", (P, 3), F32), ("eh2", (P, 8, 3), BF), ("h2A", (P, 8, 24), BF),
18	    ("eact", (P, 72), F32), ("ehid", (P, 3, 24), BF), ("epart", (P, 192), BF), ("yT", (P, 8, 24), BF),
19	)
20	ROWS = stack(moonl.ACT["mhid"][0], moonl.ACT["mpart"][0], ("erows", (24, 1024), BF))
21	PLAN = {**KEEP, **KEYS, **QUERIES, **GATE, **CACHE, **SMALL, **OUT, **PARTNER, **ACTS, **ROWS}
~~~

The lines answer: ACTS starts at FIRST_END, behind hF and fpart, and PARTNER ends at x2, so h2 has no later tenant among the tiles named at its place. The clear is then what lacks an order. Does the kernel pass when Pool waits for the three s_h2 sends in its closing loop?

The race detector names Pool's clear of s_h2 from 48 to 0 (I-9484), unordered after the increments to 16, 32 and 48. These come from the three sends of h2 in src/moonl/oproj.py line 51. Before the change, src/schedule.py line 42 held gate(s.s_h2, 3 * SENT) ahead of out_w, so the completions were waited on before the end. The change dropped that gate together with the s_f1 one. Pool's closing loop on line 84 still waits for s_mpart, s_f1, s_f2 and sent, but has no entry for s_h2, and the grep over src shows no other wait on it. An entry of three sends, 3 * SENT = 3 * 16 = 48, lets Pool wait for all increments before it clears, and out_w stays free of the old gate.

~~~diff
--- a/src/schedule.py
+++ b/src/schedule.py
@@ -81,7 +81,7 @@
     e_mlp.pool(k)
     m_rows.pool(k)
     m_rows.pool_done(k)
-    for sem, sends in ((s.s_mpart, 3), (s.s_f1, 3), (s.s_f2, 4), (s.sent, 7)):
+    for sem, sends in ((s.s_h2, 3), (s.s_mpart, 3), (s.s_f1, 3), (s.s_f2, 4), (s.sent, 7)):
         nc.gpsimd.wait_ge(sem, sends * SENT)
 def pe(k):
     k.pid_pe = k.nc.tensor.partition_id()
~~~

The check likely passes. Pool then waits for 48 on s_h2 before the clear, long after the sends went out, so the SemaphoreRace on s_h2 should vanish without a new wait on the load stream. A further race on another semaphore is the remaining risk.

~~~text
tile_stack_gte_moonl_ernie.py: 45 modules, 1890 lines
Relative error of output 0 in the simulator: 3.685e-03
Relative error of output 1 in the simulator: 6.470e-03
Relative error of output 2 in the simulator: 8.159e-03
1 passed
~~~

The fix was run again with one part left out at a time (lines of the changed kernel):
- src/ernie/attn.py:24: needed; without it: E   concourse.bass_interp.DeadlockException: Deadlock detected!
- src/ernie/attn.py:27: not needed, the check passes without it.
- src/schedule.py:84: needed; without it: E   concourse.bass_interp.WorkerRaceCondition: Worker process crashed during simulation: 2 (exit code 1), 3 (exit code 1), 4 (exit code 1), 5 (exit code 1), 6 (exit code 1), 7 (exit code 1)

What is left of the fix, which passes:

~~~diff
--- a/src/ernie/attn.py
+++ b/src/ernie/attn.py
@@ -21,7 +21,7 @@
             for j in range(SEQ):
                 last = pe.matmul(bank(k, part)[:, t, 8 * j : 8 * j + 8], e.kT[:, 11 * j + first + t, :], e.eq6[:, 0:8, j], start=t == 0 and j == 0, stop=t == n - 1 and j == SEQ - 1)
         last.then_inc(s.ep, 1)
-    k.fill(6)
+    k.fill(1)
     pe.wait_ge(s.em, 4)
     pe.transpose(k.bank.f32(4, 128, rows=(0, COLS)), e.m1[:], k.c.id_f[:]).then_inc(s.ep, 1)
     k.fill(4)
--- a/src/schedule.py
+++ b/src/schedule.py
@@ -81,7 +81,7 @@
     e_mlp.pool(k)
     m_rows.pool(k)
     m_rows.pool_done(k)
-    for sem, sends in ((s.s_mpart, 3), (s.s_f1, 3), (s.s_f2, 4), (s.sent, 7)):
+    for sem, sends in ((s.s_h2, 3), (s.s_mpart, 3), (s.s_f1, 3), (s.s_f2, 4), (s.sent, 7)):
         nc.gpsimd.wait_ge(sem, sends * SENT)
 def pe(k):
     k.pid_pe = k.nc.tensor.partition_id()
~~~

## Why

The added fills in first.py, qkv.py and attn.py raised the steps taken before the MAXIMA transpose from 41 to 68. Step 65 waits for hd 7, raised by dve_up of group 0 after e_attn.dve, which waits for that transpose behind the fill on PE. The run stopped at hd 6 and ep 4. Left out singly, the cut on attn.py line 24 brought the deadlock back, and the s_h2 entry a WorkerRaceCondition.

The first try failed with a SemaphoreRace: the dropped s_h2 gate had been weighed only for the address of h2, though it was the one wait on s_h2.

In these runs PE got through with 41 or 63 steps before the MAXIMA transpose and stopped with 68, and the s_h2 clear held where a wait for its three sends came first.

Read before the verdict: src/schedule.py:22-101, src/schedule.py:102-181, src/moonl/mlp.py:1-70, src/common/mlp.py:1-60, src/moonl/first.py:1-80, src/ernie/qkv.py:11-47, src/ernie/attn.py:1-65, src/common/fill.py:1-25.
